# Will this change to a Trainium2 kernel pass its check?

The kernel runs 3 model parts in a row (bitnet, griffin, tinyllama) on the 8 cores of one Trainium2 chip. It is written with Tile and Bass and kept as a source tree under src/, which a build step joins into one file. The check builds it, runs it in the instruction-level simulator with the race detector on, and compares the outputs with a reference. The source before the change passes.

## The change

~~~diff
--- a/src/bitnet/attention.py
+++ b/src/bitnet/attention.py
@@ -49,14 +49,17 @@
     def normalize(self):
         total, inv = self.sums
         self.k.nc.vector.reciprocal(inv, total)
-        self.k.nc.gpsimd.tensor_scalar_mul(self.p, self.p, inv)
+        self.k.nc.vector.tensor_scalar_mul(self.p, self.p, inv)
     def turn(self):
         nc, a = self.k.nc, self.k.arena
         ps = a.bank("tp", (OWN, 4, OWN), BF16)
         for b in range(self.blocks):
             nc.tensor.transpose(ps[:, b, :], self.p[:, b * OWN : (b + 1) * OWN], a["c_ident"][:OWN, :OWN])
         self.pT = a["b_pT"][:, (5 * self.c + self.i) % 3, : self.blocks, :]
-        nc.vector.tensor_copy(self.pT, ps[:, : self.blocks, :])
+        if self.i % 2:
+            nc.scalar.copy(self.pT, ps[:, : self.blocks, :])
+        else:
+            nc.vector.tensor_copy(self.pT, ps[:, : self.blocks, :])
     def mix(self):
         k, a, nc = self.k, self.k.arena, self.k.nc
         out = a.bank("acc", (128, OWN))
--- a/src/bitnet/inputs.py
+++ b/src/bitnet/inputs.py
@@ -2,8 +2,8 @@
 from src.bitnet.config import CHUNKS, D, EPS, KC, MAIN, OWN, REM0, TOKENS, XT
 from src.common.cores import BF16
 from src.common.layout import own_columns
-from src.common.mm import ACT, ALU
-from src.common.norms import rstd_from_sums
+from src.common.mm import ACT
+from src.common.norms import rstd, spread
 def load(k):
     for t, (t0, n) in enumerate(XT):
         k.stream.load(k.arena["b_xtok"][:n, t, :], k.ins["bitnet_x"][t0 : t0 + n, :], packet=2 * D)
@@ -40,23 +40,12 @@
                 nc.vector.tensor_scalar_mul(dst, ps[:, i, :], g)
 def squares(k):
     nc, a = k.nc, k.arena
-    ss = a["b_ss"][:, 0, :]
-    nc.gpsimd.memset(ss, 1.0)
+    ss = a["b_ss"]
+    nc.gpsimd.memset(ss[:], 1.0)
     for t, (_, n) in enumerate(XT):
         nc.scalar.activation(a["b_junk"][:n], a["b_xtok"][:n, t, :], ACT.Square, accum_out=ss[:n, t : t + 1])
 def scale(k):
-    nc, a = k.nc, k.arena
-    ss, rs, diag = a["b_ss"][:, 0, :], a["b_ss"][:, 1, :], a["b_diag"]
-    rstd_from_sums(k, rs[:, :3], ss[:, :3], D, EPS)
-    ps = a.bank("misc", (128, 512))
-    for t, (t0, n) in enumerate(XT):
-        r, ident = rs[:n, t : t + 1], a["c_ident"][:n, :n]
-        hi, lo = diag[:n, t, 0, :n], diag[:n, t, 1, :n]
-        nc.vector.tensor_scalar_mul(hi, ident, r)
-        nc.vector.scalar_tensor_tensor(lo, ident, r, hi, op0=ALU.mult, op1=ALU.subtract)
-        for i, part in enumerate((hi, lo)):
-            nc.tensor.matmul(ps[:, t0 : t0 + n], lhsT=a["c_ones"][:n, :], rhs=part, start=i == 0, stop=i == 1)
-    nc.vector.tensor_copy(a["b_rb"][:], ps[:, :TOKENS])
+    spread(k, k.arena["b_rb"][:], rstd(k, k.arena["b_ss"][:], D, EPS), XT)
 def residual(k):
     nc, a = k.nc, k.arena
     ident = a["c_ident"]
--- a/src/bitnet/mlp.py
+++ b/src/bitnet/mlp.py
@@ -1,7 +1,7 @@
 from src.bitnet.config import D, EPS, FFC, FFR, KC, MAIN, OWN, REM0, TC
 from src.common.layout import chunks, in_blocks, in_runs, own_columns
 from src.common.mm import ACT, chain
-from src.common.norms import rstd_from_sums
+from src.common.norms import rstd, spread
 from src.common.sums import added, partial
 def load(k):
     a = k.arena
@@ -21,28 +21,22 @@
     for c in range(2):
         k.nc.gpsimd.memset(k.arena[f"b_hidr{c}"][64:, :], 0.0)
 def scales(k, c, sums):
-    nc, a = k.nc, k.arena
-    ps = a.bank("misc", (128, 512))
-    nc.tensor.matmul(ps[:, :TC], lhsT=a["c_ones8"][:], rhs=sums[:, :TC], start=True, stop=True)
+    a = k.arena
+    ps = a.bank("misc", (OWN, 4))
     for h in range(2):
-        nc.tensor.matmul(
-            ps[:, h * OWN : (h + 1) * OWN],
-            lhsT=a["c_half"][:, h, :],
-            rhs=sums[:, TC:],
-            start=False,
-            stop=True,
-            skip_group_check=True,
+        chain(
+            k.nc,
+            ps[:, h : h + 1],
+            [(sums[:, h * OWN : (h + 1) * OWN], a["c_ones8"][:]), (sums[:, TC:], a["c_half"][:, h : h + 1])],
         )
-    rs, r3 = a[f"b_r3{c}"][:, 0, :], a[f"b_r3{c}"][:, 1, :]
-    rstd_from_sums(k, rs, ps[:, :TC], D, EPS)
-    nc.vector.tensor_mul(r3, rs, rs)
-    nc.vector.tensor_mul(r3, r3, rs)
+    r3 = rstd(k, ps[:, :2], D, EPS, cube=True)
+    spread(k, a[f"b_r3{c}"][:], r3, [(0, OWN), (OWN, OWN)])
 def gated(k, dst, c, turn, gate, up, n):
     nc, a = k.nc, k.arena
     relu, act = (a["b_gated"][:n, turn % 2, j, :] for j in range(2))
     nc.scalar.activation(relu, gate, ACT.Relu)
     nc.vector.tensor_mul(act, relu, up)
-    nc.vector.tensor_mul(relu, relu, a[f"b_r3{c}"][:n, 1, :])
+    nc.vector.tensor_mul(relu, relu, a[f"b_r3{c}"][:n])
     nc.vector.tensor_mul(dst, act, relu)
 def gate_up(k, c, landed, sums):
     nc, a, w = k.nc, k.arena, k.arena["b_wgu"]
@@ -54,7 +48,7 @@
             last = chain(nc, ps[:], ((w[:, i, j, m * 128 : (m + 1) * 128], rhs[i]) for i in range(KC)))
         if m == 0:
             scales(k, c, sums)
-            k.stream.hold(last)
+            k.marks[f"b_gate{c}"] = last
         gated(k, a[f"b_hid{c}"][:, m, :], c, m, gate[:], up[:], 128)
     def last():
         ps = a.bank("acc", (128, TC))
@@ -65,7 +59,7 @@
         relu, act = a["b_gated"][:64, 0, 0, :], a["b_gated"][:64, 1, 0, :]
         nc.scalar.activation(relu, ps[:64, :], ACT.Relu)
         nc.vector.tensor_mul(act, relu, up)
-        nc.vector.tensor_mul(relu, relu, a[f"b_r3{c}"][:64, 1, :])
+        nc.vector.tensor_mul(relu, relu, a[f"b_r3{c}"][:64])
         nc.vector.tensor_mul(a[f"b_hidr{c}"][:64], act, relu)
     return [lambda m=m: group(m) for m in range(3)] + [last]
 def down(k, c):
--- a/src/bitnet/plan.py
+++ b/src/bitnet/plan.py
@@ -8,8 +8,7 @@
         Buf("b_xtok", (128, 3, D), BF16, B_QKV, B_QKV),
         Buf("b_junk", (128, D), BF16, B_QKV, B_QKV),
         Buf("b_xT", (128, KC, TOKENS), BF16, B_QKV, B_QKV),
-        Buf("b_ss", (128, 2, 4), F32, B_QKV, B_QKV),
-        Buf("b_diag", (128, 3, 2, 128), BF16, B_QKV, B_QKV),
+        Buf("b_ss", (128, 3), F32, B_QKV, B_QKV),
         Buf("b_rb", (128, TOKENS), F32, B_QKV, B_QKV),
         Buf("b_cs", (128, 3, 4, 64), BF16, B_QKV, B_QKV),
         Buf("b_cosT", (128, 3, TOKENS), F32, B_QKV, B_QKV),
@@ -50,7 +49,7 @@
             Buf("b_xg" + c, (128, 2, TC), BF16, B_WO, B_DOWN),
             Buf("b_xgr" + c, (128, OWN), BF16, B_WO, B_DOWN),
             Buf("b_st" + c, (1, TC + OWN), F32, B_WO, B_DOWN),
-            Buf("b_r3" + c, (128, 2, TC), F32, B_MLP, B_MLP),
+            Buf("b_r3" + c, (128, TC), F32, B_MLP, B_MLP),
             Buf("b_hid" + c, (128, 3, TC), BF16, B_MLP, B_MLP),
             Buf("b_hidr" + c, (128, TC), BF16, B_ATT, B_MLP),
             Buf("b_y" + c, (128, 2, TC), BF16, B_MLP, G_MLP),
--- a/src/common/consts.py
+++ b/src/common/consts.py
@@ -1,26 +1,23 @@
-from concourse import mybir
 from src.common.arena import Buf
 from src.common.cores import BF16, F32
+from src.common.mm import ALU
 MASKED = -32768.0
 ALWAYS = (0, 99)
 def buffers():
     return [
         Buf("c_ident", (128, 128), BF16, *ALWAYS),
         Buf("c_ones", (128, 128), BF16, *ALWAYS),
-        Buf("c_ones8", (8, 128), F32, *ALWAYS),
-        Buf("c_half", (8, 2, 128), F32, *ALWAYS),
+        Buf("c_ones8", (8, 1), F32, *ALWAYS),
+        Buf("c_half", (8, 2), F32, *ALWAYS),
     ]
 def make(k):
     nc, a = k.nc, k.arena
     ident, ones = a["c_ident"], a["c_ones"]
     nc.gpsimd.memset(ones[:], 1.0)
     nc.gpsimd.affine_select(
-        ident[:], ones[:], pattern=[[-1, 128]], compare_op=mybir.AluOpType.is_equal, fill=0.0, base=0, channel_multiplier=1
+        ident[:], ones[:], pattern=[[-1, 128]], compare_op=ALU.is_equal, fill=0.0, base=0, channel_multiplier=1
     )
     nc.vector.memset(a["c_ones8"][:], 1.0)
     for h in range(2):
-        nc.vector.tensor_reduce(
-            out=a["c_half"][:, h, 0:1], in_=ident[:8, h:8:2], op=mybir.AluOpType.add, axis=k.X
-        )
-        nc.vector.tensor_copy(a["c_half"][:, h, 1:], a["c_half"][:, h, 0:1].to_broadcast([8, 127]))
+        nc.vector.tensor_reduce(out=a["c_half"][:, h : h + 1], in_=ident[:8, h:8:2], op=ALU.add, axis=k.X)
 
--- a/src/common/norms.py
+++ b/src/common/norms.py
@@ -1,15 +1,14 @@
 from src.common.arena import Buf
 from src.common.consts import ALWAYS
-from src.common.cores import F32
+from src.common.cores import BF16, F32
 from src.common.mm import ALU, chain
 from src.common.rsqrt import rsqrt
+TILE = 128
 def buffers():
-    return [Buf("n_mean", (128, 160), F32, *ALWAYS), Buf("n_step", (128, 160), F32, *ALWAYS)]
-def rstd_from_sums(k, out, sums, width, eps):
-    p, n = out.shape
-    mean, step = (k.arena[b][:p, :n] for b in ("n_mean", "n_step"))
-    k.nc.vector.tensor_scalar(mean, sums, 1.0 / width, eps, op0=ALU.mult, op1=ALU.add)
-    rsqrt(k, out, mean, step)
+    return [
+        Buf("n_cols", (TILE, 4, 4), F32, *ALWAYS),
+        Buf("n_diag", (TILE, 2, 2, TILE), BF16, *ALWAYS),
+    ]
 def own_sums(k, row, squares):
     nc = k.nc
     ps, at = k.arena.bank("misc", (1, 512)), 0
@@ -22,9 +21,34 @@
     rows = k.landing.stats(c, row.shape[-1])
     k.exchange.gather((rows, row, "R p n -> S (R p) n"))
     return rows
+def tiles(n):
+    count = n if n <= TILE else n // 2
+    return [(t, count) for t in range(0, n, count)]
+def rstd(k, sums, width, eps, cube=False):
+    p, j = sums.shape
+    mean, r, step = (k.arena["n_cols"][:p, i, :j] for i in range(3))
+    k.nc.vector.tensor_scalar(mean, sums, 1.0 / width, eps, op0=ALU.mult, op1=ALU.add)
+    rsqrt(k, r, mean, step)
+    if cube:
+        k.nc.vector.tensor_mul(step, r, r)
+        k.nc.vector.tensor_mul(r, step, r)
+    return r
+def spread(k, out, r, spans):
+    nc, a = k.nc, k.arena
+    ps = a.bank("misc", (128, 512))
+    for j, (t0, n) in enumerate(spans):
+        hi, lo = (a["n_diag"][:n, j % 2, i, :n] for i in range(2))
+        ident, col = a["c_ident"][:n, :n], r[:n, j : j + 1]
+        nc.vector.tensor_scalar_mul(hi, ident, col)
+        nc.vector.scalar_tensor_tensor(lo, ident, col, hi, op0=ALU.mult, op1=ALU.subtract)
+        for i, part in enumerate((hi, lo)):
+            nc.tensor.matmul(ps[:, t0 : t0 + n], lhsT=a["c_ones"][:n, :], rhs=part, start=i == 0, stop=i == 1)
+    end = spans[-1][0] + spans[-1][1]
+    nc.scalar.copy(out, ps[:, :end])
 def rstd_of_rows(k, out, rows, width, eps):
-    ps = k.arena.bank("misc", (128, 512))
-    n = rows.shape[-1]
-    k.nc.tensor.matmul(ps[:, :n], lhsT=k.arena["c_ones8"][:], rhs=rows, start=True, stop=True)
-    rstd_from_sums(k, out, ps[:, :n], width, eps)
+    spans = tiles(out.shape[-1])
+    ps = k.arena.bank("misc", (TILE, 4))
+    for j, (t0, n) in enumerate(spans):
+        k.nc.tensor.matmul(ps[:n, j : j + 1], lhsT=rows[:, t0 : t0 + n], rhs=k.arena["c_ones8"][:], start=True, stop=True)
+    spread(k, out, rstd(k, ps[: spans[0][1], : len(spans)], width, eps), spans)
 
--- a/src/common/rsqrt.py
+++ b/src/common/rsqrt.py
@@ -1,7 +1,7 @@
 from concourse import mybir
 from src.common.mm import ALU
 GUESS = 0x5F3759DF
-STEPS = 4
+STEPS = 3
 def rsqrt(k, y, x, t):
     nc = k.nc
     bits = lambda ap: ap.bitcast(mybir.dt.int32)
--- a/src/common/sums.py
+++ b/src/common/sums.py
@@ -23,7 +23,7 @@
     for g in range(groups):
         for r in range(8):
             at = r * width + g * n
-            nc.tensor.matmul(
+            k.marks["added"] = nc.tensor.matmul(
                 ps[:, g * n : (g + 1) * n],
                 lhsT=k.arena["c_ident"][:],
                 rhs=landed[:, at : at + n],
--- a/src/griffin/gates.py
+++ b/src/griffin/gates.py
@@ -21,7 +21,7 @@
     for j, (name, bias) in enumerate((("tr", 2), ("ti", 4))):
         for m in range(2):
             ps = a.bank("acc", (128, n))
-            chain(nc, ps[:], ((own_columns(w[:, i, j, :], m), x[i]) for i in range(KC)))
+            k.marks[f"g_gates{c}"] = chain(nc, ps[:], ((own_columns(w[:, i, j, :], m), x[i]) for i in range(KC)))
             nc.scalar.activation(
                 a[f"g_{name}{c}"][:, m, :], ps[:], ACT.Tanh, bias=h[:, bias + m : bias + m + 1], scale=0.5
             )
--- a/src/griffin/mlp.py
+++ b/src/griffin/mlp.py
@@ -16,7 +16,7 @@
         gate, up = (a["g_gated"][:, m % 2, j, :n] for j in range(2))
         for j, dst in enumerate((gate, up)):
             ps = a.bank("acc", (128, n))
-            chain(nc, ps[:], ((w[:, i, j, m * 128 : (m + 1) * 128], x[i]) for i in range(KC)))
+            k.marks[f"g_gate{c}{m}"] = chain(nc, ps[:], ((w[:, i, j, m * 128 : (m + 1) * 128], x[i]) for i in range(KC)))
             if m == j == 0:
                 rstd_of_rows(k, rs[:], sums, D, EPS)
             nc.vector.tensor_mul(dst, ps[:], rs[:])
--- a/src/main.py
+++ b/src/main.py
@@ -28,7 +28,7 @@
     with ExitStack() as stack:
         sbuf = stack.enter_context(tc.sbuf_pool(name="arena", bufs=1))
         psum = {t: stack.enter_context(tc.psum_pool(name="banks_" + t, bufs=n)) for t, n in BANKS.items()}
-        k = SimpleNamespace(tc=tc, nc=tc.nc, ins=ins, outs=outs, rows=vectors(), X=mybir.AxisListType.X)
+        k = SimpleNamespace(tc=tc, nc=tc.nc, ins=ins, outs=outs, rows=vectors(), X=mybir.AxisListType.X, marks={})
         k.arena = Arena(sbuf, psum, buffers(k.rows))
         k.rows.k, k.stream, k.landing, k.outputs = k, Stream(k), Landing(k), Outputs(k, 2)
         run(k)
--- a/src/schedule.py
+++ b/src/schedule.py
@@ -85,15 +85,16 @@
         b_mlp.finish(k, c, y[c])
         out[c] = g_hand.hand_over(k, c)
     def load():
-        for part in (g_in.load, g_gates.load, g_proj.load, g_mlp.load):
+        k.stream.hold(k.marks["b_gate0"])
+        for part in (g_in.load, g_gates.load, g_proj.load):
             part(k)
+    def load_next():
+        k.stream.hold(k.marks["added"])
+        g_mlp.load(k)
     weave(b_mlp.gate_up(k, 0, *x1[0]), (1, [load]), (4, [lambda: down(0)]))
-    weave(b_mlp.gate_up(k, 1, *x1[1]), (2, [lambda: finish(0)]), (4, [lambda: down(1)]))
+    weave(b_mlp.gate_up(k, 1, *x1[1]), (3, [lambda: finish(0), load_next]), (4, [lambda: down(1)]))
     k.arena.enter(stages.B_DOWN)
     b_out.output(k, 0)
-    t_cache.load_keys(k)
-    g_mlp.load_down(k)
-    t_cache.load_values(k)
     t_rot.matrices(k)
     t_rot.mask(k)
     return out, lambda: finish(1)
@@ -103,16 +104,16 @@
     u[0] = g_in.u_branch(k, 0, *x[0])
     g_in.side_branch(k, 0, x[0][0])
     finish_bitnet()
-    t_cache.turn_keys(k, 0, 32)
     b_out.output(k, 1)
     k.arena.enter(stages.G_GATE)
     ts[0] = g_gates.gates(k, 0, u[0])
+    k.stream.hold(k.marks["g_gates0"])
+    t_cache.load_keys(k)
+    k.outputs.store(0)
     u[1] = g_in.u_branch(k, 1, *x[1])
     g_in.side_branch(k, 1, x[1][0])
-    t_cache.turn_keys(k, 32, 60)
+    t_cache.turn_keys(k, 0, 60)
     k.arena.enter(stages.G_WO)
-    t_cache.load_weights(k)
-    k.outputs.store(0)
     x1[0] = g_proj.project(k, 0, ts[0])
     ts[1] = g_gates.gates(k, 1, u[1])
     def project():
@@ -122,7 +123,11 @@
     def down(c):
         y[c] = g_mlp.down(k, c)
     k.arena.enter(stages.G_MLP)
-    weave(g_mlp.gate_up(k, 0, *x1[0]), (2, [project]))
+    def load():
+        k.stream.hold(k.marks["g_gate00"])
+        for part in (g_mlp.load_down, t_cache.load_weights, t_cache.load_values):
+            part(k)
+    weave(g_mlp.gate_up(k, 0, *x1[0]), (1, [load]), (2, [project]))
     weave(g_mlp.gate_up(k, 1, *x1[1]), (4, [lambda: down(1), lambda: down(0)]))
     k.arena.enter(stages.G_DOWN)
     finish(1)
~~~

## Review

The change moves the key, weight and value loads and the output store in src/schedule.py: which lines stand there now?

~~~text
$ cat -n src/schedule.py | sed -n '81,160p'
81	    k.arena.enter(stages.B_MLP)
82	    def down(c):
83	        y[c] = b_mlp.down(k, c)
84	    def finish(c):
85	        b_mlp.finish(k, c, y[c])
86	        out[c] = g_hand.hand_over(k, c)
87	    def load():
88	        for part in (g_in.load, g_gates.load, g_proj.load, g_mlp.load):
89	            part(k)
90	    weave(b_mlp.gate_up(k, 0, *x1[0]), (1, [load]), (4, [lambda: down(0)]))
91	    weave(b_mlp.gate_up(k, 1, *x1[1]), (2, [lambda: finish(0)]), (4, [lambda: down(1)]))
92	    k.arena.enter(stages.B_DOWN)
93	    b_out.output(k, 0)
94	    t_cache.load_keys(k)
95	    g_mlp.load_down(k)
96	    t_cache.load_values(k)
97	    t_rot.matrices(k)
98	    t_rot.mask(k)
99	    return out, lambda: finish(1)
100	def griffin(k, x, finish_bitnet):
101	    u, ts, x1, y = {}, {}, {}, {}
102	    k.arena.enter(stages.G_IN)
103	    u[0] = g_in.u_branch(k, 0, *x[0])
104	    g_in.side_branch(k, 0, x[0][0])
105	    finish_bitnet()
106	    t_cache.turn_keys(k, 0, 32)
107	    b_out.output(k, 1)
108	    k.arena.enter(stages.G_GATE)
109	    ts[0] = g_gates.gates(k, 0, u[0])
110	    u[1] = g_in.u_branch(k, 1, *x[1])
111	    g_in.side_branch(k, 1, x[1][0])
112	    t_cache.turn_keys(k, 32, 60)
113	    k.arena.enter(stages.G_WO)
114	    t_cache.load_weights(k)
115	    k.outputs.store(0)
116	    x1[0] = g_proj.project(k, 0, ts[0])
117	    ts[1] = g_gates.gates(k, 1, u[1])
118	    def project():
119	        x1[1] = g_proj.project(k, 1, ts[1])
120	    def finish(c):
121	        g_mlp.finish(k, c, y[c])
122	    def down(c):
123	        y[c] = g_mlp.down(k, c)
124	    k.arena.enter(stages.G_MLP)
125	    weave(g_mlp.gate_up(k, 0, *x1[0]), (2, [project]))
126	    weave(g_mlp.gate_up(k, 1, *x1[1]), (4, [lambda: down(1), lambda: down(0)]))
127	    k.arena.enter(stages.G_DOWN)
128	    finish(1)
129	    out = t_qkv.hand_over(k)
130	    finish(0)
131	    for c in (1, 0):
132	        g_out.output(k, c)
133	    return out
134	def tinyllama(k, x, sums):
135	    k.arena.enter(stages.T_QKV)
136	    t_qkv.project(k, x, sums)
137	    t_qkv.turn(k)
138	    k.arena.enter(stages.T_ATT)
139	    banks, new = t_att.scores(k)
140	    t_att.maxima(k, banks, new)
141	    t_att.weights(k, banks, new)
142	    mixes = t_att.mix(k)
143	    k.arena.enter(stages.T_WO)
144	    t_out.output(k, mixes)
~~~

The file layout is still unknown. Which files does src/ hold?

~~~text
$ wc -l src/*
    1 src/NAME
   93 src/bitnet/attention.py
   19 src/bitnet/config.py
   71 src/bitnet/inputs.py
   93 src/bitnet/mlp.py
   14 src/bitnet/output.py
   68 src/bitnet/plan.py
   47 src/bitnet/proj.py
   48 src/bitnet/qkv.py
   34 src/bitnet/rotary.py
  206 src/build.py
   58 src/common/arena.py
   25 src/common/consts.py
   11 src/common/cores.py
   70 src/common/exchange.py
   23 src/common/landing.py
   11 src/common/layout.py
   19 src/common/mm.py
   29 src/common/norms.py
   30 src/common/outputs.py
   54 src/common/rows.py
   13 src/common/rsqrt.py
    1 src/common/stages.py
   18 src/common/stream.py
   33 src/common/sums.py
   11 src/common/weave.py
   11 src/griffin/config.py
   46 src/griffin/gates.py
   14 src/griffin/handover.py
   44 src/griffin/inputs.py
   40 src/griffin/mlp.py
    6 src/griffin/output.py
   47 src/griffin/plan.py
   22 src/griffin/proj.py
   34 src/main.py
  144 src/schedule.py
  104 src/tinyllama/attention.py
   27 src/tinyllama/cache.py
   12 src/tinyllama/config.py
   26 src/tinyllama/output.py
   43 src/tinyllama/plan.py
   42 src/tinyllama/qkv.py
   33 src/tinyllama/rotary.py
 1795 total
~~~

Lines 90 to 126 show the loads now issued after B_DOWN and around G_WO; the listing names 43 files. How does src/common/arena.py place buffers by stage, and how does it guard reuse?

~~~text
$ cat -n src/common/arena.py | sed -n '1,58p'
1	from dataclasses import dataclass
2	from concourse import mybir
3	SBUF_BYTES = 203 * 1024
4	ALIGN = 32
5	SIZE = {mybir.dt.bfloat16: 2, mybir.dt.float32: 4, mybir.dt.int32: 4}
6	@dataclass(frozen=True)
7	class Buf:
8	    name: str
9	    shape: tuple
10	    dtype: object
11	    first: int
12	    last: int
13	    @property
14	    def bytes(self):
15	        n = SIZE[self.dtype]
16	        for s in self.shape[1:]:
17	            n *= s
18	        return -(-n // ALIGN) * ALIGN
19	ORDERS = (
20	    lambda b: (-b.bytes, b.first, b.name),
21	    lambda b: (-b.bytes * (b.last - b.first + 1), b.name),
22	    lambda b: (-min(b.last - b.first, 8), -b.bytes, b.name),
23	)
24	def place(bufs, limit=SBUF_BYTES):
25	    plans = [_place(bufs, order) for order in ORDERS]
26	    end, offsets = min(plans, key=lambda p: p[0])
27	    assert end <= limit, f"SBUF plan: ends at {end} bytes, limit {limit}"
28	    return offsets
29	def _place(bufs, order):
30	    done, offsets = [], {}
31	    for b in sorted(bufs, key=order):
32	        taken = sorted((o, o + c.bytes) for c, o in done if c.first <= b.last and b.first <= c.last)
33	        at = 0
34	        for lo, hi in taken:
35	            if at + b.bytes <= lo:
36	                break
37	            at = max(at, hi)
38	        done.append((b, at))
39	        offsets[b.name] = at
40	    return max(o + b.bytes for b, o in done), offsets
41	class Arena:
42	    def __init__(self, sbuf, psum, bufs):
43	        self.sbuf, self.psum = sbuf, psum
44	        self.bufs = {b.name: b for b in bufs}
45	        assert len(self.bufs) == len(bufs), "two buffers share a name"
46	        self.offsets = place(bufs)
47	        self.tiles, self.stage = {}, 0
48	    def enter(self, stage):
49	        assert stage > self.stage
50	        self.stage = stage
51	    def __getitem__(self, name):
52	        b = self.bufs[name]
53	        assert b.first <= self.stage <= b.last, f"{name}: stages {b.first} to {b.last}, used in {self.stage}"
54	        if name not in self.tiles:
55	            self.tiles[name] = self.sbuf.tile(list(b.shape), b.dtype, name=name, offset=self.offsets[name])
56	        return self.tiles[name]
57	    def bank(self, tag, shape, dtype=mybir.dt.float32):
58	        return self.psum[tag].tile(list(shape), dtype, name=f"ps_{tag}", tag=tag)
~~~

The order of lines 81 to 144 of src/schedule.py is known. What does hold do in src/common/stream.py, and which queue do the loads use?

~~~text
$ cat -n src/common/stream.py | sed -n '1,18p'
1	from concourse import mybir
2	SYNC = mybir.DependencyInfo(mybir.DependencyClass.Sync, mybir.DependencyReason.DATA)
3	PACKET = 512
4	class Stream:
5	    def __init__(self, k):
6	        self.k, self.gate = k, None
7	    def hold(self, until):
8	        self.gate = until
9	    def load(self, dst, src, packet=PACKET):
10	        load = self.k.nc.sync.dma_start(out=dst, in_=src, max_dma_last_dim=packet)
11	        if self.gate is not None:
12	            self.k.tc.add_manual_dep(load.ins, self.gate.ins.name, SYNC, reason="loads wait for an exchange")
13	            self.gate = None
14	        return load
15	    def small(self, dst, src):
16	        return self.k.nc.gpsimd.dma_start(out=dst, in_=src)
17	    def store(self, out, tile):
18	        return self.k.nc.sync.dma_start(out=out, in_=tile)
~~~

The stage numbers are needed for every lifetime. Which stage names and arena entries are in src/, and which are the users of the misc bank, marks and holds?

~~~text
$ grep -rnE 'B_QKV, .*=|enter\(|BANKS|def bank|\.bank\("misc"|\.marks|\.hold\(' src
src/main.py:12:BANKS = {"acc": 5, "tp": 2, "misc": 1}
src/main.py:30:        psum = {t: stack.enter_context(tc.psum_pool(name="banks_" + t, bufs=n)) for t, n in BANKS.items()}
src/schedule.py:68:    k.arena.enter(stages.B_ATT)
src/schedule.py:70:    k.arena.enter(stages.B_WO)
src/schedule.py:81:    k.arena.enter(stages.B_MLP)
src/schedule.py:92:    k.arena.enter(stages.B_DOWN)
src/schedule.py:102:    k.arena.enter(stages.G_IN)
src/schedule.py:108:    k.arena.enter(stages.G_GATE)
src/schedule.py:113:    k.arena.enter(stages.G_WO)
src/schedule.py:124:    k.arena.enter(stages.G_MLP)
src/schedule.py:127:    k.arena.enter(stages.G_DOWN)
src/schedule.py:135:    k.arena.enter(stages.T_QKV)
src/schedule.py:138:    k.arena.enter(stages.T_ATT)
src/schedule.py:143:    k.arena.enter(stages.T_WO)
src/common/stages.py:1:B_QKV, B_ATT, B_WO, B_MLP, B_DOWN, G_IN, G_GATE, G_WO, G_MLP, G_DOWN, T_QKV, T_ATT, T_WO = range(13)
src/common/arena.py:48:    def enter(self, stage):
src/common/arena.py:57:    def bank(self, tag, shape, dtype=mybir.dt.float32):
src/common/norms.py:15:    ps, at = k.arena.bank("misc", (1, 512)), 0
src/common/norms.py:26:    ps = k.arena.bank("misc", (128, 512))
src/tinyllama/attention.py:17:    new = a.bank("misc", (OWN, OWN, GROUPS))
src/tinyllama/attention.py:84:    total = a.bank("misc", (DH, OWN, GROUPS))
src/bitnet/inputs.py:51:    ps = a.bank("misc", (128, 512))
src/bitnet/mlp.py:25:    ps = a.bank("misc", (128, 512))
src/bitnet/mlp.py:57:            k.stream.hold(last)
~~~

The lifetimes decide whether the moved loads write to free memory. Which buffers and stages are in src/tinyllama/plan.py?

~~~text
$ cat -n src/tinyllama/plan.py | sed -n '1,43p'
1	from src.common.arena import Buf
2	from src.common.cores import BF16, F32
3	from src.common.stages import B_DOWN, G_DOWN, G_GATE, G_IN, G_WO, T_ATT, T_QKV, T_WO
4	from src.tinyllama.config import BLOCKS, COLS, DH, GROUPS, KC, MAIN, OWN, SEQS
5	def buffers():
6	    return [
7	        Buf("t_wq", (128, KC, GROUPS * DH), BF16, G_WO, T_QKV),
8	        Buf("t_wkv", (128, KC, 2 * DH), BF16, G_WO, T_QKV),
9	        Buf("t_kc", (128, OWN, BLOCKS, DH), BF16, B_DOWN, G_GATE),
10	        Buf("t_vc", (128, OWN, BLOCKS, DH), BF16, B_DOWN, T_ATT),
11	        Buf("t_kT", (128, OWN * BLOCKS // 2, 128), BF16, G_IN, T_ATT),
12	        Buf("t_wo", (128, KC, MAIN), BF16, G_WO, T_WO),
13	        Buf("t_rot", (128, 2, 128), BF16, B_DOWN, T_QKV),
14	        Buf("t_sgn", (128, 2), F32, B_DOWN, T_QKV),
15	        Buf("t_mask", (OWN, OWN, GROUPS), BF16, B_DOWN, T_ATT),
16	        Buf("t_xg", (128, 2, SEQS), BF16, G_DOWN, T_WO),
17	        Buf("t_sq", (128, 2, SEQS), BF16, G_DOWN, T_QKV),
18	        Buf("t_st", (1, SEQS), F32, G_DOWN, T_WO),
19	        Buf("t_rs", (128, SEQS), F32, T_QKV, T_QKV),
20	        Buf("t_qraw", (128, 4, SEQS), BF16, T_QKV, T_QKV),
21	        Buf("t_kvraw", (128, SEQS), BF16, T_QKV, T_QKV),
22	        Buf("t_q", (128, OWN, GROUPS), BF16, T_QKV, T_ATT),
23	        Buf("t_knew", (DH, OWN), BF16, T_QKV, T_ATT),
24	        Buf("t_vnew", (OWN, 2 * DH), BF16, B_DOWN, T_ATT),
25	        Buf("t_mx", (128, 4, OWN // 2, GROUPS), F32, T_ATT, T_ATT),
26	        Buf("t_mxb", (128, OWN, GROUPS), BF16, T_ATT, T_ATT),
27	        Buf("t_mxc", (COLS // 2, 2), F32, T_ATT, T_ATT),
28	        Buf("t_diag", (COLS // 2, 2, COLS // 2), BF16, T_ATT, T_ATT),
29	        Buf("t_top", (128, OWN, GROUPS), F32, T_ATT, T_ATT),
30	        Buf("t_d", (128, 2, OWN * BLOCKS // 2, GROUPS), F32, T_ATT, T_ATT),
31	        Buf("t_p", (128, 2, OWN * BLOCKS // 2, GROUPS), BF16, T_ATT, T_ATT),
32	        Buf("t_dnew", (OWN, OWN, GROUPS), F32, T_ATT, T_ATT),
33	        Buf("t_pnew", (OWN, OWN, GROUPS), BF16, T_ATT, T_ATT),
34	        Buf("t_rec", (DH, OWN, GROUPS), F32, T_ATT, T_ATT),
35	        Buf("t_odd", (DH, OWN, GROUPS), F32, T_ATT, T_ATT),
36	        Buf("t_mix", (128, GROUPS // 2, OWN), BF16, T_ATT, T_WO),
37	        Buf("t_y", (128, 2, SEQS), BF16, T_WO, T_WO),
38	        Buf("t_ytok", (SEQS, MAIN), BF16, T_WO, T_WO),
39	    ]
40	def rows(r):
41	    r.add("t_g_a", 256, 1, lambda k: k.ins["tinyllama_g_a"].rearrange("(o n) -> o n", o=1))
42	    for name in ("cos", "sin"):
43	        r.add("t_" + name, 128, 1, lambda k, name=name: k.ins["tinyllama_" + name][:, :], repeat=4)
~~~

The change moves g_mlp.load and g_mlp.load_down. Which buffers and stages are in src/griffin/plan.py?

~~~text
$ cat -n src/griffin/plan.py | sed -n '1,47p'
1	from src.common.arena import Buf
2	from src.common.cores import BF16, F32
3	from src.common.stages import B_DOWN, B_MLP, B_WO, G_DOWN, G_GATE, G_IN, G_MLP, G_WO, T_QKV, T_WO
4	from src.griffin.config import CHUNKS, D, FFC, KC, MAIN, TAPS, TOKENS
5	VECTORS = ("g_a", "b_y", "b_u", "rate", "b_r", "b_i", "b_o", "g_m")
6	def buffers():
7	    out = [
8	        Buf("g_wyu", (128, KC, 2, MAIN), BF16, B_MLP, G_GATE),
9	        Buf("g_wri", (128, KC, 2, MAIN), BF16, B_MLP, G_WO),
10	        Buf("g_wo", (128, KC, MAIN), BF16, B_MLP, G_MLP),
11	        Buf("g_wgu", (128, KC, 2, FFC), BF16, B_MLP, G_DOWN),
12	        Buf("g_wd", (128, FFC // 128, D), BF16, B_DOWN, G_DOWN),
13	        Buf("g_u", (128, 2, TAPS - 1 + TOKENS), F32, B_DOWN, G_GATE),
14	        Buf("g_half", (128, 8), F32, B_WO, G_WO),
15	        Buf("g_gated", (128, 2, 2, CHUNKS[0][1]), F32, G_MLP, G_DOWN),
16	        Buf("g_part0", (128, 8 * 2 * CHUNKS[0][1]), BF16, G_MLP, T_QKV),
17	        Buf("g_part1", (128, 8 * 2 * CHUNKS[1][1]), BF16, G_MLP, T_QKV),
18	    ]
19	    for c, (_, n) in enumerate(CHUNKS):
20	        c = str(c)
21	        out += [
22	            Buf("g_xg" + c, (128, 2, n), BF16, B_MLP, G_GATE),
23	            Buf("g_sq" + c, (128, 2, n), BF16, B_MLP, G_MLP),
24	            Buf("g_st" + c, (1, n), F32, B_MLP, G_GATE),
25	            Buf("g_st2" + c, (1, n), F32, G_WO, G_DOWN),
26	            Buf("g_rs" + c, (128, n), F32, G_IN, G_GATE),
27	            Buf("g_rs2" + c, (128, n), F32, G_MLP, G_DOWN),
28	            Buf("g_tmp" + c, (128, 2, 2, n), F32, G_IN, G_GATE),
29	            Buf("g_side" + c, (128, 2, n), BF16, G_IN, G_WO),
30	            Buf("g_uc" + c, (128, 2, n), F32, G_IN, G_WO),
31	            Buf("g_ub" + c, (128, 2, n), BF16, G_IN, G_WO),
32	            Buf("g_tr" + c, (128, 2, n), F32, G_GATE, G_WO),
33	            Buf("g_ti" + c, (128, 2, n), F32, G_GATE, G_WO),
34	            Buf("g_root" + c, (128, 2, n), F32, G_GATE, G_WO),
35	            Buf("g_trail" + c, (128, 2, n), F32, G_GATE, G_WO),
36	            Buf("g_ts" + c, (128, 2, n), BF16, G_GATE, G_MLP),
37	            Buf("g_x1" + c, (128, 2, n), F32, G_WO, G_DOWN),
38	            Buf("g_x1g" + c, (128, 2, n), BF16, G_WO, G_DOWN),
39	            Buf("g_hid" + c, (128, FFC // 128, n), BF16, G_MLP, G_DOWN),
40	            Buf("g_y" + c, (128, 2, n), BF16, G_DOWN, T_WO),
41	            Buf("g_ytok" + c, (80, 2, MAIN), BF16, G_DOWN, T_WO),
42	        ]
43	    return out
44	def rows(r):
45	    for name in VECTORS:
46	        r.add("g_" + name, 256, 1, lambda k, name=name: k.ins["griffin_" + name].rearrange("(o n) -> o n", o=1))
47	    r.add("g_taps", 256, TAPS, lambda k: k.ins["griffin_taps"][:, :])
~~~

Offsets come from first fit over lifetimes, so smaller buffers shift others. Hazards opened: the one misc bank, a blocked sync queue. The weave positions in src/schedule.py place loads and finish between groups. How does src/bitnet/mlp.py use partial sums, the misc bank and the scales?

~~~text
$ cat -n src/bitnet/mlp.py | sed -n '1,80p'
1	from src.bitnet.config import D, EPS, FFC, FFR, KC, MAIN, OWN, REM0, TC
2	from src.common.layout import chunks, in_blocks, in_runs, own_columns
3	from src.common.mm import ACT, chain
4	from src.common.norms import rstd_from_sums
5	from src.common.sums import added, partial
6	def load(k):
7	    a = k.arena
8	    for j, name in enumerate(("gate", "up")):
9	        w = k.ins["bitnet_w_" + name]
10	        k.stream.load(a["b_wgu"][:, :16, j, :], in_runs(w[:REM0, :], 16), packet=2 * FFC)
11	        k.stream.load(a["b_wgu"][:, 16:, j, :], in_blocks(w[REM0:, :]), packet=2 * FFC)
12	def load_down(k):
13	    a, w = k.arena, k.ins["bitnet_w_down"]
14	    k.nc.gpsimd.memset(a["b_wdr"][:], 0.0)
15	    for m in range(3):
16	        k.stream.load(a["b_wd"][:, m, :], w[m * 128 : (m + 1) * 128, :])
17	    k.stream.load(a["b_wdr"][16:64, :], w[384:FFC, :])
18	def pair_up(k):
19	    for j in range(2):
20	        k.nc.gpsimd.tensor_copy(k.arena["b_wgur"][:, :, j, :], k.arena["b_wgu"][:, :, j, FFC - 64 :])
21	    for c in range(2):
22	        k.nc.gpsimd.memset(k.arena[f"b_hidr{c}"][64:, :], 0.0)
23	def scales(k, c, sums):
24	    nc, a = k.nc, k.arena
25	    ps = a.bank("misc", (128, 512))
26	    nc.tensor.matmul(ps[:, :TC], lhsT=a["c_ones8"][:], rhs=sums[:, :TC], start=True, stop=True)
27	    for h in range(2):
28	        nc.tensor.matmul(
29	            ps[:, h * OWN : (h + 1) * OWN],
30	            lhsT=a["c_half"][:, h, :],
31	            rhs=sums[:, TC:],
32	            start=False,
33	            stop=True,
34	            skip_group_check=True,
35	        )
36	    rs, r3 = a[f"b_r3{c}"][:, 0, :], a[f"b_r3{c}"][:, 1, :]
37	    rstd_from_sums(k, rs, ps[:, :TC], D, EPS)
38	    nc.vector.tensor_mul(r3, rs, rs)
39	    nc.vector.tensor_mul(r3, r3, rs)
40	def gated(k, dst, c, turn, gate, up, n):
41	    nc, a = k.nc, k.arena
42	    relu, act = (a["b_gated"][:n, turn % 2, j, :] for j in range(2))
43	    nc.scalar.activation(relu, gate, ACT.Relu)
44	    nc.vector.tensor_mul(act, relu, up)
45	    nc.vector.tensor_mul(relu, relu, a[f"b_r3{c}"][:n, 1, :])
46	    nc.vector.tensor_mul(dst, act, relu)
47	def gate_up(k, c, landed, sums):
48	    nc, a, w = k.nc, k.arena, k.arena["b_wgu"]
49	    rest = landed[:, 16 * TC :].rearrange("p (j t) -> p j t", j=4)
50	    rhs = chunks(landed, TC) + [rest[:, j, :] for j in range(4)]
51	    def group(m):
52	        gate, up = (a.bank("acc", (128, TC)) for _ in range(2))
53	        for j, ps in enumerate((gate, up)):
54	            last = chain(nc, ps[:], ((w[:, i, j, m * 128 : (m + 1) * 128], rhs[i]) for i in range(KC)))
55	        if m == 0:
56	            scales(k, c, sums)
57	            k.stream.hold(last)
58	        gated(k, a[f"b_hid{c}"][:, m, :], c, m, gate[:], up[:], 128)
59	    def last():
60	        ps = a.bank("acc", (128, TC))
61	        pairs = a["b_wgur"][:].rearrange("p i j n -> p i (j n)")
62	        chain(nc, ps[:], ((pairs[:, i, :], rhs[i]) for i in range(KC)))
63	        up = a["b_gated"][64:128, 0, 1, :]
64	        nc.scalar.copy(up, ps[64:128, :])
65	        relu, act = a["b_gated"][:64, 0, 0, :], a["b_gated"][:64, 1, 0, :]
66	        nc.scalar.activation(relu, ps[:64, :], ACT.Relu)
67	        nc.vector.tensor_mul(act, relu, up)
68	        nc.vector.tensor_mul(relu, relu, a[f"b_r3{c}"][:64, 1, :])
69	        nc.vector.tensor_mul(a[f"b_hidr{c}"][:64], act, relu)
70	    return [lambda m=m: group(m) for m in range(3)] + [last]
71	def down(k, c):
72	    a = k.arena
73	    hid, hidr, w, wr = a[f"b_hid{c}"], a[f"b_hidr{c}"], a["b_wd"], a["b_wdr"]
74	    def terms(cols):
75	        return [(w[:, m, cols], hid[:, m, :]) for m in range(3)] + [(wr[:, cols], hidr[:])]
76	    main = lambda g: terms(slice(g // 2 * MAIN + g % 2, g // 2 * MAIN + MAIN, 2))
77	    rest = lambda g: terms(slice(REM0 + g * 128, REM0 + (g + 1) * 128))
78	    part, partr = a["b_part"], a["b_partr"]
79	    partial(k, part[:], 16, main)
80	    partial(k, partr[:], 4, rest)
~~~

Does the step count 3 change the place of the result in src/common/rsqrt.py?

~~~text
$ cat -n src/common/rsqrt.py | sed -n '1,13p'
1	from concourse import mybir
2	from src.common.mm import ALU
3	GUESS = 0x5F3759DF
4	STEPS = 4
5	def rsqrt(k, y, x, t):
6	    nc = k.nc
7	    bits = lambda ap: ap.bitcast(mybir.dt.int32)
8	    nc.vector.tensor_scalar(bits(t), bits(x), 1, None, op0=ALU.logical_shift_right)
9	    nc.vector.tensor_scalar(bits(y), bits(t), -1, GUESS, op0=ALU.mult, op1=ALU.add)
10	    for _ in range(STEPS):
11	        nc.vector.scalar_tensor_tensor(t, y, -0.5, y, op0=ALU.mult, op1=ALU.mult)
12	        nc.vector.tensor_mul(t, t, x)
13	        nc.vector.scalar_tensor_tensor(y, t, 1.5, y, op0=ALU.add, op1=ALU.mult)
~~~

rsqrt ends in y for any STEPS. When does weave in src/common/weave.py run inserted parts?

~~~text
$ cat -n src/common/weave.py | sed -n '1,11p'
1	def weave(steps, *others):
2	    at = {}
3	    for index, more in others:
4	        at.setdefault(index, []).extend(more)
5	    for i, step in enumerate(steps):
6	        for one in at.pop(i, ()):
7	            one()
8	        step()
9	    for index in sorted(at):
10	        for one in at[index]:
11	            one()
~~~

SBUF ranges and spans depend on values still missing from print. What are the constants and config of bitnet and tinyllama, including XT, TC, OWN and SEQS?

~~~text
$ grep -rnE '^(XT|TC|OWN|SEQS|TOKENS|TILES|FFC|FFR|REM0|MAIN|D|KC|MIX|DH|BLOCKS|GROUPS|COLS|EPS|FF|HPP|LAG_[A-Z]+)\b.*=' src
src/griffin/config.py:2:D = 2048
src/griffin/config.py:3:KC = D // 128
src/griffin/config.py:4:MAIN = D // 8
src/griffin/config.py:5:TOKENS = 256
src/griffin/config.py:7:FF = 4096
src/griffin/config.py:8:FFC = FF // 8
src/griffin/config.py:10:EPS = 1e-06
src/tinyllama/config.py:1:D = 2048
src/tinyllama/config.py:2:KC = D // 128
src/tinyllama/config.py:3:MAIN = D // 8
src/tinyllama/config.py:4:SEQS = 48
src/tinyllama/config.py:5:OWN = SEQS // 2
src/tinyllama/config.py:7:GROUPS, DH = 8, 64
src/tinyllama/config.py:9:BLOCKS = PAST // 128
src/tinyllama/config.py:10:COLS = OWN * GROUPS
src/tinyllama/config.py:12:EPS = 1e-06
src/bitnet/config.py:1:D = 2560
src/bitnet/config.py:2:KC = D // 128
src/bitnet/config.py:3:DH = 128
src/bitnet/config.py:4:HPP = 5
src/bitnet/config.py:5:GROUPS = 4
src/bitnet/config.py:6:TOKENS = 320
src/bitnet/config.py:8:TC = 160
src/bitnet/config.py:9:OWN = 80
src/bitnet/config.py:10:TILES = TOKENS // OWN
src/bitnet/config.py:11:XT = ((0, 128), (128, 128), (256, 64))
src/bitnet/config.py:12:MIX = 2 * TC + OWN
src/bitnet/config.py:13:MAIN = 256
src/bitnet/config.py:14:REM0 = 2048
src/bitnet/config.py:15:FF = 3456
src/bitnet/config.py:16:FFC = FF // 8
src/bitnet/config.py:17:FFR = FFC - 384
src/bitnet/config.py:19:EPS = 1e-06
src/bitnet/attention.py:8:LAG_TURN, LAG_MIX = 2, 3
~~~

weave keeps finish(0) before down(1) at index 4; the spans include 128/128/64, 80/80 and 48; the gate mark precedes its load. Do the docs name a width limit for one-column matmuls or a rule on pool rotation?

~~~text
$ grep -rnE 'bufs=1|oldest tile|slot.*(wait|release|free)|moving.*(free|size|column)|fp32.*(moving|matmul).*(even|multiple|column)' docs
(library or docs, not printed)
~~~

The docs grep showed a moving maximum but no lower limit, and, in 02-tile.md lines 48 and 206, waits between overlapping placed tiles and a refused build where the slot an instruction needs is freed only by a later one on the same engine. The body of the pool code stayed unread. Does the changed kernel pass the check?

## Verdict

1. The change moves loads and store(0), adds marks, turns column statistics into [p, j] tiles with spread, and drops one Newton step.
2. Sync queue: each gate (b_gate0, added, g_gates0, g_gate00) is issued before its load, and hold is consumed by the next load (stream.py 11-13). No wait points forward.
3. Lifetimes: t_kc in G_GATE, g_wd, t_vc and t_wq in G_MLP, g_wgu in B_MLP lie within their plan stages (plan.py of griffin 8-12, tinyllama 7-12).
4. Partial sums: finish(0) still precedes down(1) at index 4, so the order before b_part is rewritten stays.
5. One misc bank: rstd reads the statistics before spread takes the slot, and the caller does not use the old tile afterwards. The slot rule was seen only in a docs line, so closure is likely, not proved.
6. Groups: scales finishes column 0 before column 1; TC 160 gives 80/80, SEQS 48 stays whole. n_diag has two turns and tracked reuse.
7. Values: r3 stays rs cubed; three Newton steps are likely ample; hi plus lo keeps about 16 bits.
8. Memory: n_mean and n_step (1280), c_ones8 (512) and c_half (1024) become 64, 1024, 32 and 32 bytes. The first-fit end was not computed; it stays open but likely fits.
9. The one-column fp32 matmul has no lower limit seen. The risk that weighs most is point 5; it likely comes out well.

Forecast: passes.

## The check

~~~text
tile_stack_bitnet_griffin_tinyllama.py: 41 modules, 1642 lines
Relative error of output 0 in the simulator: 5.387e-03
Relative error of output 1 in the simulator: 6.938e-03
Relative error of output 2 in the simulator: 7.004e-03
1 passed
~~~

## What the pass rests on

The run passed with errors up to 7.004e-03. Lines 71 to 80 of src/bitnet/mlp.py showed that both chunks fill b_part; the send was not shown. What do down and finish send and read in the lines after?

~~~text
$ cat -n src/bitnet/mlp.py | sed -n '64,87p'
64	    return [lambda m=m: group(m) for m in range(3)] + [last]
65	def down(k, c):
66	    a = k.arena
67	    hid, hidr, w, wr = a[f"b_hid{c}"], a[f"b_hidr{c}"], a["b_wd"], a["b_wdr"]
68	    def terms(cols):
69	        return [(w[:, m, cols], hid[:, m, :]) for m in range(3)] + [(wr[:, cols], hidr[:])]
70	    main = lambda g: terms(slice(g // 2 * MAIN + g % 2, g // 2 * MAIN + MAIN, 2))
71	    rest = lambda g: terms(slice(REM0 + g * 128, REM0 + (g + 1) * 128))
72	    part, partr = a["b_part"], a["b_partr"]
73	    partial(k, part[:], 16, main)
74	    partial(k, partr[:], 4, rest)
75	    landed = k.landing.data(f"b_sum{c}", 16 * TC + 8 * OWN)
76	    by_core = lambda ap: ap.rearrange("p (s n) -> p s n", s=8)
77	    k.exchange.scatter(
78	        (by_core(landed[:, : 16 * TC]), by_core(part[:]), "R p S n -> S p R n"),
79	        (by_core(landed[:, 16 * TC :]), by_core(partr[:]), "R p S n -> S p R n"),
80	    )
81	    return landed
82	def finish(k, c, landed):
83	    nc, a = k.nc, k.arena
84	    rest = added(k, landed[:, 16 * TC :], 1)
85	    main = added(k, landed[:, : 16 * TC], 2)
86	    nc.vector.tensor_add(a[f"b_y{c}"][:], main[:].rearrange("p (m t) -> p m t", m=2), a[f"b_x1{c}"][:])
87	    nc.vector.tensor_add(a[f"b_yr{c}"][:], rest[:], a[f"b_x1r{c}"][:])
~~~

The settling of send semaphores stands in src/common/exchange.py. Where in lib/concourse/tile.py is acquire_for_writing described?

~~~text
$ grep -rnE 'acquire_for_writing|overwrit' lib/concourse/tile.py
(library or docs, not printed)
~~~

Two exchanges after a send settle it. How many exchanges does the hand over in src/griffin/handover.py make?

~~~text
$ cat -n src/griffin/handover.py | sed -n '1,14p'
1	from src.common.layout import share
2	from src.common.mm import ACT
3	from src.common.norms import own_sums, share_sums
4	from src.griffin.config import CHUNKS
5	def hand_over(k, c):
6	    nc, a, n = k.nc, k.arena, CHUNKS[c][1]
7	    y, xg, sq, st = (a[f"{x}{c}"] for x in ("b_y", "g_xg", "g_sq", "g_st"))
8	    for m in range(2):
9	        nc.vector.tensor_scalar_mul(xg[:, m, :], y[:, m, :n], k.rows.col("g_g_a", m))
10	    landed = k.landing.data(f"g_x{c}", 16 * n)
11	    k.exchange.gather(share(landed, xg[:]))
12	    nc.scalar.activation(sq[:], y[:, :, :n], ACT.Square)
13	    own_sums(k, st[:], [[sq[:, m, :] for m in range(2)]])
14	    return landed, share_sums(k, c, st[:])
~~~

The hand over makes two gathers, so with two sends left unsettled they settle b_sum0's send before down(1). The lib grep pointed to tile.py lines 629, 666, 742 and 755; what do lines 625 to 690 ask of a source that is overwritten?

~~~text
$ cat -n lib/concourse/tile.py | sed -n '625,690p'
(library or docs, not printed)
~~~

Lines 632 to 645 of tile.py say that for a send with local_sem= Tile does not follow its completion, and that the kernel has to announce the increment, in the arm that issued the send, by a wait_inc that names the sources in acquire_for_writing. What does the check report when finish(0) comes after down(1)?

The change moved finish(0) from index 2 to 3, still before down(1) at index 4. The two gathers of its hand over make src/common/exchange.py settle the local semaphore of chunk 0's b_sum scatter, whose sources are b_part and b_partr. With finish(0) at index 5, down(1) refills these two buffers through partial while that scatter is among the two unsettled sends. Nothing then orders the remote DMA reads with the vector and scalar writes, so the race detector should report a write that meets a DMA read.

~~~diff
--- a/src/schedule.py
+++ b/src/schedule.py
@@ -92,7 +92,7 @@
         k.stream.hold(k.marks["added"])
         g_mlp.load(k)
     weave(b_mlp.gate_up(k, 0, *x1[0]), (1, [load]), (4, [lambda: down(0)]))
-    weave(b_mlp.gate_up(k, 1, *x1[1]), (3, [lambda: finish(0), load_next]), (4, [lambda: down(1)]))
+    weave(b_mlp.gate_up(k, 1, *x1[1]), (5, [lambda: finish(0), load_next]), (4, [lambda: down(1)]))
     k.arena.enter(stages.B_DOWN)
     b_out.output(k, 0)
     t_rot.matrices(k)
~~~

Data race: the race detector should report a RaceCondition on b_part, between the remote DMA read of chunk 0's scatter and a vector or scalar copy of down(1).

~~~text
tile_stack_bitnet_griffin_tinyllama.py: 41 modules, 1642 lines
E   concourse.bass_interp.WorkerRaceCondition: Worker process crashed during simulation: 1 (exit code 1), 2 (exit code 1), 3 (exit code 1), 4 (exit code 1), 5 (exit code 1), 6 (exit code 1), 7 (exit code 1), 8 (exit code 1)
E   Worker 1 raised bass_rust.RaceCondition: Single-core race (core 0)
E   WRITE(b_part_1335) without proper synchronization with prior op READ(b_part_1335) that updates collective_15_88 to 16, but this WRITE only waited on collective_15_88 >= 0. The prior op reads the source of core 0's remote-DMA group 11: 2 of 8 directions arrived; core 0 semaphore 115: arrival value 2, this WRITE is ordered after 0; core 4 semaphore 115: arrival value 24, this WRITE is ordered after 0 (semaphore values counted in increments since the start of the program).
E   Prior Instruction I-1433 :  PL RemoteDMABroadcastHostgenTriggerAnt wait:S[Activation_88]>=53 out=[dt.bfloat16@l_a2_151_set:[[3200, 128], [1, 2560]]] in=[dt.bfloat16@b_part_1335_set:[[2560, 128], [1, 2560]]] contiguous_bytes=640 remote_sem=115 remote_sem_name=collective_14_88 local_sem_update=SyncUpdate(sync_type='semaphore', id=116, ant_name='collective_15_88', update_mode='sem-add-imm', update_value=16, update_reg=None) src_stride_d=640 src_stride_i=262144 src_stride_j=0 dst_stride_s=640 dst_stride_i=262144 dst_stride_j=0 dim_i=128 dim_j=1 dst_shared=False cce=0 cce_dtype=0 replica_group_size=8 port_peer_only=False  layer=timed_kernel
E   Current Instruction I-1645 : DVE TensorCopy wait:S[PE_88]>=774 out=[dt.bfloat16@b_part_1335_set:[[2560, 128], [1, 480]]] in=[dt.float32@ps_acc_1632_set:[[480, 128], [1, 480]]]  update:S[DVE_88]++1 layer=timed_kernel
E   Prior READ AP: PhysicalAccessPattern(ap=[[2560, 128], [1, 320]], offset=0, dtype=dt.bfloat16, dynamic_ap_info=None, memref='b_part_1335', memsetref='b_part_1335_set', shape_register=None, bass_ap=None)
E   Current WRITE AP: PhysicalAccessPattern(ap=[[2560, 128], [1, 480]], offset=0, dtype=dt.bfloat16, dynamic_ap_info=None, memref='b_part_1335', memsetref='b_part_1335_set', shape_register=None, bass_ap=None)
E   Shadow view of prior READ:1099
E   Shadow view of current WRITE:1035
E   Prior Instruction Traceback:
E     File "test_sim_stack_bitnet_griffin_tinyllama.py", line 1161, in test_tile_stack_bitnet_griffin_tinyllama
E       _rtest()
E     File "test_sim_stack_bitnet_griffin_tinyllama.py", line 867, in test_tile_stack_bitnet_griffin_tinyllama
E       _ret = tile_stack_bitnet_griffin_tinyllama_kernel(tc, ins, outs)
E     File "src/main.py:34, in tile_stack_bitnet_griffin_tinyllama_kernel
E       schedule__run(k)
E     File "src/schedule.py:49, in schedule__run
E       griffin_in = schedule__bitnet_mlp(k, mixes)
E     File "src/schedule.py:94, in schedule__bitnet_mlp
E       common_weave__weave(bitnet_mlp__gate_up(k, 0, *x1[0]), (1, [load]), (4, [lambda: down(0)]))
E     File "src/common/weave.py:11, in common_weave__weave
E       one()
E     File "src/schedule.py:94, in <lambda>
E       common_weave__weave(bitnet_mlp__gate_up(k, 0, *x1[0]), (1, [load]), (4, [lambda: down(0)]))
E     File "src/schedule.py:83, in down
E       y[c] = bitnet_mlp__down(k, c)
E     File "src/bitnet/mlp.py:77, in bitnet_mlp__down
E       k.exchange.scatter(
E     File "src/common/exchange.py:31, in scatter
E       self._broadcast(moves, "rearrange")
E     File "src/common/exchange.py:35, in _broadcast
E       total += self.cc.remote_dma_broadcast_einops(dst, src, remote_sem=sem, local_sem=read, **{kind: pattern})
E     File "concourse/tile.py", line 989, in remote_dma_broadcast_einops
E     File "concourse/bass.py", line 830, in remote_dma_broadcast_einops
E   Current Instruction Traceback:
E     File "test_sim_stack_bitnet_griffin_tinyllama.py", line 1161, in test_tile_stack_bitnet_griffin_tinyllama
E       _rtest()
E     File "test_sim_stack_bitnet_griffin_tinyllama.py", line 867, in test_tile_stack_bitnet_griffin_tinyllama
...
E     File "src/common/mm.py:19, in common_mm__evacuate
E       k.nc.vector.tensor_copy(dst, ps)
E   caused by RuntimeError: in instruction I-1645: OpDebugInfo(OpDebugInfoData { op_name: None, tensorizer_id: None, filename: Some("tile_stack_bitnet_griffin_tinyllama.py"), lineno: Some(93), bass_funcname: Some("common_mm__evacuate"), kernel_name: Some("test_tile_stack_bitnet_griffin_tinyllama:timed_kernel"), 
E   (The other workers' errors are in this exception's `raised`, and on stderr.)
1 failed
~~~

## Why

The changed kernel passed, with relative errors of at most 7.004e-03; that run isolates no single cause. In src/schedule.py, finish(0) moves from index 2 to 3 but still precedes down(1) at index 4. The two gathers of its hand over make src/common/exchange.py, which leaves two sends unsettled, settle chunk 0's b_sum scatter before down(1) refills b_part. With finish(0) and load_next at index 5, worker 1 raised RaceCondition: a DVE TensorCopy into b_part was ordered after no increment of collective_15_88, the local semaphore of that scatter. The failed run does not test the three Newton steps. In these runs, refilling b_part held with finish(0)'s gathers between the two down calls, and raced with them after down(1).

Read before the verdict: src/schedule.py:81-160, src/common/arena.py:1-58, src/common/stream.py:1-18, src/tinyllama/plan.py:1-43, src/griffin/plan.py:1-47, src/bitnet/mlp.py:1-80, src/common/rsqrt.py:1-13, src/common/weave.py:1-11.
